# Will this change to a Trainium2 kernel pass its check?

The kernel runs 3 model parts in a row (beit, qwen317, starcoder3) on the 8 cores of one Trainium2 chip. It is written with Tile and Bass and kept as a source tree under src/, which a build step joins into one file. The check builds it, runs it in the instruction-level simulator with the race detector on, and compares the outputs with a reference. The source before the change passes.

## The change

~~~diff
--- a/src/sections/second.py
+++ b/src/sections/second.py
@@ -18,21 +18,19 @@
     mlp.turn_pe(k, Q, 1)
     mlp.down_pe(k, Q, 0, lambda: mlp.turn_pe(k, Q, 2))
     q_mlp.up_pe(k, 3)
+    q_mlp.up_pe(k, 4)
+    mlp.turn_pe(k, Q, 3)
     s_norm.sum_pe(k, 0)
-    q_mlp.up_pe(k, 4)
-    s_norm.total_pe(k, 0)
-    mlp.turn_pe(k, Q, 3)
-    q_mlp.up_pe(k, 5)
+    q_mlp.up_pe(k, 5, lambda: s_norm.total_pe(k, 0))
     mlp.turn_pe(k, Q, 4)
     mlp.down_pe(k, Q, 1, lambda: mlp.turn_pe(k, Q, 5))
     s_mlp.up_pe(k, 0)
     s_norm.rows_pe(k, 0)
     s_mlp.up_pe(k, 1)
-    s_norm.sum_pe(k, 1)
     mlp.turn_pe(k, S, 0)
-    s_mlp.up_pe(k, 2)
+    s_mlp.up_pe(k, 2, lambda: s_norm.sum_pe(k, 1))
+    mlp.turn_pe(k, S, 1)
     s_norm.total_pe(k, 1)
-    mlp.turn_pe(k, S, 1)
     mlp.down_pe(k, S, 0, lambda: mlp.turn_pe(k, S, 2))
     s_norm.rows_pe(k, 1)
 def act(k):
@@ -42,8 +40,8 @@
         q_mlp.up_act(k, u)
     mlp.down_act(k, Q, 0)
     q_mlp.up_act(k, 3)
+    q_mlp.up_act(k, 4)
     s_norm.out_act(k, 0)
-    q_mlp.up_act(k, 4)
     s_norm.root_act(k, 0)
     k.warm("Silu", 6)
     q_mlp.up_act(k, 5)
@@ -71,9 +69,9 @@
     mlp.order_dve(k, Q, 1)
     mlp.down_dve(k, Q, 0)
     q_mlp.up_dve(k, 3)
-    s_norm.out_dve(k, 0)
     q_mlp.up_dve(k, 4)
     mlp.turn_dve(k, Q, 3)
+    s_norm.out_dve(k, 0)
     s_norm.moments_dve(k, 0)
     s_norm.norm_dve(k, 0)
     q_mlp.up_dve(k, 5)
@@ -82,12 +80,12 @@
     s_norm.order_dve(k, 0)
     mlp.order_dve(k, S, 0)
     mlp.down_dve(k, Q, 1)
+    mlp.turn_dve(k, S, 0)
     s_norm.out_dve(k, 1)
-    mlp.turn_dve(k, S, 0)
+    mlp.turn_dve(k, S, 1)
     s_norm.moments_dve(k, 1)
+    mlp.turn_dve(k, S, 2)
     s_norm.norm_dve(k, 1)
-    mlp.turn_dve(k, S, 1)
-    mlp.turn_dve(k, S, 2)
     s_norm.order_dve(k, 1)
     mlp.order_dve(k, S, 1)
     mlp.down_dve(k, S, 0)
--- a/src/star/load.py
+++ b/src/star/load.py
@@ -18,7 +18,7 @@
     bias = k.ins["starcoder3_b_down"][:].rearrange("(j c) -> j c", j=8)
     out.append((k.sb("s_bd")[:], bias.unsqueeze(1).to_broadcast([8, 16, 384]), None))
     down = rows(k, "starcoder3_w_down")
-    windows = (("m_u", 4), ("p_in0", 16)), (("m_u", 5),), (("m_u", 6), ("p_in1", 16))
+    windows = (("m_u", 4), ("p_in0", 16)), (("m_u", 5),), (("m_u", 6),)
     for m in range(2 * CHUNKS):
         out.append((k.sb("s_wdown")[:, m, :], down[:, m, :], windows[m // 2]))
     assert len(out) == END - WUP
--- a/src/star/mlp.py
+++ b/src/star/mlp.py
@@ -11,7 +11,7 @@
     down, down_load, part, recv = "s_wdown", load.WDOWN, "s_part", "s_recv"
     unit, half, first, chunks, sent = 6, 2, 8, 6, 64
     before = 4
-def up_pe(k, u):
+def up_pe(k, u, halfway=None):
     nc, s, a, c, n = k.nc.tensor, k.sem, u // CHUNKS, u % CHUNKS, M.unit + u
     if a == 0:
         stream.landed(k, nc, load.WUP + c)
@@ -23,6 +23,8 @@
     nc.matmul(ps, k.sb("ones")[0:1, :], k.sb("s_bup")[0:1, c * CHUNK : (c + 1) * CHUNK], start=True, stop=False)
     for j in range(FT):
         ordered(k, M, a, j)
+        if halfway and j == FT // 2:
+            halfway()
         mm = nc.matmul(ps, k.sb(f"s_hx{a}")[:, j, :], k.sb("s_wup")[:, j, c * CHUNK : (c + 1) * CHUNK], start=False, stop=j == FT - 1)
     mm.then_inc(s["m_u"], 1)
 def up_act(k, u):
~~~

## Review

The diff drops the wait pair ("p_in1", 16) from the third window of src/star/load.py and reorders s_norm steps in src/sections/second.py. Which tiles do the loads of src/star/load.py write, and which windows gate the s_wdown pieces?

~~~text
$ cat -n src/star/load.py | sed -n '1,60p'
1	from src.beit.load import rows
2	from src.common.mlp import CHUNK, CHUNKS
3	from src.qwen.load import END as QWEN_END
4	WUP = QWEN_END
5	LATE = WUP + CHUNKS
6	BUP = LATE + 1
7	BDOWN = BUP + 1
8	WDOWN = BDOWN + 1
9	END = WDOWN + 2 * CHUNKS
10	LAST = 23
11	def loads(k):
12	    out, up = [], rows(k, "starcoder3_w_up")
13	    for c in range(CHUNKS):
14	        at = slice(c * CHUNK, (c + 1) * CHUNK)
15	        out.append((k.sb("s_wup")[:, 0:LAST, at], up[:, 0:LAST, at], (("u_m", 4), ("h2_in0", 16))))
16	    out.append((k.sb("s_wup")[:, LAST, :], up[:, LAST, :], (("x_p", 3),)))
17	    out.append((k.sb("s_bup")[0:1, :], k.ins["starcoder3_b_up"][:].unsqueeze(0), (("m_o", 8),)))
18	    bias = k.ins["starcoder3_b_down"][:].rearrange("(j c) -> j c", j=8)
19	    out.append((k.sb("s_bd")[:], bias.unsqueeze(1).to_broadcast([8, 16, 384]), None))
20	    down = rows(k, "starcoder3_w_down")
21	    windows = (("m_u", 4), ("p_in0", 16)), (("m_u", 5),), (("m_u", 6), ("p_in1", 16))
22	    for m in range(2 * CHUNKS):
23	        out.append((k.sb("s_wdown")[:, m, :], down[:, m, :], windows[m // 2]))
24	    assert len(out) == END - WUP
25	    return out
~~~

The s_wdown pieces are loaded in pairs under windows[m // 2]; the third pair, m 4 and 5, would keep the wait on m_u at 6 and lose p_in1 at 16. Which memory lies under s_wdown, and who increments or waits on p_in1 and m_u?

~~~text
$ grep -rnE 's_wdown|p_in|"m_u"|_wdown|s_hx|"s_wup"|q_wup|p_recv|p_part|"x_p"' src
src/qwen/mlp.py:8:    down, down_load, part, recv = "q_wdown", load.WDOWN, "q_part", "q_recv"
src/qwen/mlp.py:23:    mm.then_inc(s["m_u"], 1)
src/qwen/mlp.py:26:    nc.wait_ge(s["m_u"], u + 1)
src/qwen/plan.py:6:    weights, end = stack(W2, ("q_wqkv", (128, 16, 512), BF), ("q_wo", (128, 2, 2048), BF), ("q_wgu", (128, 3, 2, 16, 256), BF), ("q_wdown", (128, 6, 2048), BF))
src/qwen/load.py:22:    out += [(k.sb("q_wdown")[:, m, :], down[:, m, :], handed if m < 3 else joined) for m in range(6)]
src/qwen/oproj.py:7:SEMS = ("x_o", "x_ed", "x_ea", "x_p", "x_d", "x_sq")
src/qwen/oproj.py:43:    rows.add_up(k, k.bank(3), k.sb("q_recv_o")[:, a, :], FT).then_inc(s["x_p"], 1)
src/qwen/oproj.py:47:    nc.matmul(k.bank(3)[:, 256:272], k.sb("ones32")[:].to_broadcast([128, 128]), k.sb("r_tok")[:, a, 0:16], start=True, stop=True).then_inc(s["x_p"], 1)
src/qwen/oproj.py:50:    nc.wait_ge(s["x_p"], 2 * a + 1)
src/qwen/oproj.py:62:    nc.wait_ge(s["x_p"], 2 * a + 2)
src/sections/third.py:5:USED = ("spread", "ident", "ones", "m_hid", "m_tok", "s_hx1", "s_bup", "s_wup", "s_wdown", "s_part", "s_recv", "s_res", *FIRST_USED)
src/sections/second.py:9:FIRST_USED = ("q_hx0", "q_hx1", "m_tok", "s_hx0", "s_hx1", "s_bup", "q_recv", "q_y1T", "q_y1", "m_hid", "m_silu", "s_mom", "s_t", "s_h", "s_h_all", "s_wup", "s_wdown", "s_bd", "s_res", "s_part", "s_recv", "s_xa", "s_xb", "s_xr")
src/sections/second.py:10:USED = (*FIRST_USED, "b_y0", "ident", "pick", "ones", "ones32", "twos32", "eps5", "eps6", "warm", "vecs2", "b_y0T", "q_recv_o", "q_h2T", "q_h2_all", "q_wgu", "q_wdown", "q_part", "q_x1T",
src/common/mlp.py:4:SEMS = ("m_o", "m_u", "m_s", "m_h", "m_t", "m_e", "m_d", "m_ed", "m_ea", "p_sent")
src/common/mlp.py:5:REMOTE = ("p_in0", "p_in1", "p_in2", "p_in3")
src/common/mlp.py:74:    exchange.scatter(k, k.sb(M.recv)[:, a, :], k.sb(M.part)[:, a, :], "R (S q) c -> S (R q) c", f"p_in{M.half + a}", "p_sent")
src/beit/mlp.py:45:            mm = nc.matmul(k.bank(PAIR[a] + n), k.sb("b_hidT")[:, m, a * 128 : (a + 1) * 128], k.sb("b_wdown")[:, m, n * 512 : (n + 1) * 512], start=m == 0, stop=m == MT - 1)
src/beit/plan.py:6:                       ("b_wup", (128, 8, 512), BF), ("b_wdown", (128, 4, 1024), BF))
src/beit/load.py:27:    out.append((k.sb("b_wdown")[:], rows(k, "beit_w_down"), (("l_qe", 3 * TILES), ("l_ve", TILES))))
src/star/norm.py:11:    nc.wait_ge(s[f"p_in{a}"], exchange.LANDED)
src/star/mlp.py:10:    arrived, gathered, input, tiles, order = "h3_in", "s_h_all", "s_hx", FT, 8
src/star/mlp.py:11:    down, down_load, part, recv = "s_wdown", load.WDOWN, "s_part", "s_recv"
src/star/mlp.py:26:        mm = nc.matmul(ps, k.sb(f"s_hx{a}")[:, j, :], k.sb("s_wup")[:, j, c * CHUNK : (c + 1) * CHUNK], start=False, stop=j == FT - 1)
src/star/mlp.py:27:    mm.then_inc(s["m_u"], 1)
src/star/mlp.py:30:    nc.wait_ge(s["m_u"], n + 1)
src/star/mlp.py:40:    nc.wait_ge(s[f"p_in{2 + a}"], exchange.LANDED)
src/star/plan.py:5:    up, end = stack(W1, ("s_wup", (128, 24, 768), BF), ("s_bd", (128, 384), BF), ("s_res", (128, 2, 384), F32),
src/star/plan.py:10:    down, _ = stack(W2 + 24_576, ("s_wdown", (128, 6, 3072), BF))
src/star/plan.py:15:    inputs = stack(ACTS + 8_192, ("s_hx0", (128, 24, 128), BF), ("s_bup", (1, 768), BF))[0] + stack(ACTS, ("s_hx1", (128, 24, 128), BF))[0]
src/star/load.py:15:        out.append((k.sb("s_wup")[:, 0:LAST, at], up[:, 0:LAST, at], (("u_m", 4), ("h2_in0", 16))))
src/star/load.py:16:    out.append((k.sb("s_wup")[:, LAST, :], up[:, LAST, :], (("x_p", 3),)))
src/star/load.py:21:    windows = (("m_u", 4), ("p_in0", 16)), (("m_u", 5),), (("m_u", 6), ("p_in1", 16))
src/star/load.py:23:        out.append((k.sb("s_wdown")[:, m, :], down[:, m, :], windows[m // 2]))
~~~

The grep showed s_wdown at W2 + 24_576 (src/star/plan.py:10), q_wgu stacked on W2 in src/qwen/plan.py:6, m_u counted at src/qwen/mlp.py:23 and src/star/mlp.py:27, and p_in waits in src/star/norm.py:11. Hazard one: m 4 and 5 overwrite something p_in1 guarded. What else is stacked from W2 in src/qwen/plan.py?

~~~text
$ cat -n src/qwen/plan.py | sed -n '1,45p'
1	from src.common import mlp
2	from src.common.arena import stack
3	from src.common.kit import BF, F32
4	from src.common.layout import ACTS, TAIL, W1, W2
5	def plan():
6	    weights, end = stack(W2, ("q_wqkv", (128, 16, 512), BF), ("q_wo", (128, 2, 2048), BF), ("q_wgu", (128, 3, 2, 16, 256), BF), ("q_wdown", (128, 6, 2048), BF))
7	    assert end == ACTS
8	    early, end = stack(TAIL, ("q_ss", (16, 2), F32), ("q_ss_all", (128, 2), F32), ("q_cs", (128, 2, 2, 64), BF), ("q_gn", (128, 2, 128), BF))
9	    attn, end = stack(ACTS + 20_480, ("q_un", (128, 2, 512), F32), ("q_rope", (128, 4, 3, 64), F32), ("q_qk", (128, 2, 3, 128), BF), ("q_qkT", (128, 2, 3, 128), BF))
10	    assert end == ACTS + 30_720
11	    attn2, end = stack(ACTS + 34_816, ("q_junk", (128, 3, 128), BF), ("q_v", (128, 2, 128), BF), ("q_p", (128, 2, 2, 256), BF), ("q_pT", (128, 2, 4, 128), BF),
12	                       ("q_small", (128, 64), F32))
13	    assert end <= ACTS + 40_960
14	    attn3, end = stack(ACTS + 45_568, ("b_hg", (128, 2, 256), BF), ("q_mixT", (128, 2, 2, 128), BF))
15	    attn4, end = stack(ACTS + 49_152, ("q_tab", (128, 2, 4, 3, 64), F32))
16	    recv, end = stack(W1 + 35_328, ("q_recv_o", (128, 2, 2048), BF))
17	    assert end == W2
18	    recv2, _ = stack(W2, ("q_recv", (128, 2, 2048), BF))
19	    wide, _ = stack(ACTS, ("q_h_all", (128, 2, 8, 256), BF), ("q_h2_all", (128, 2, 8, 256), BF))
20	    turned = stack(ACTS + 8_192, ("q_hT0", (128, 16, 128), BF))[0] + stack(ACTS + 30_720, ("q_hT1", (128, 16, 128), BF))[0]
21	    inputs, _ = stack(ACTS + 28_672, ("q_hx0", (128, 16, 128), BF), ("q_hx1", (128, 16, 128), BF))
22	    tok, _ = stack(TAIL + 64, ("m_tok", (128, 2, 256), BF))
23	    part, _ = stack(ACTS, ("q_part", (128, 2, 2048), BF))
24	    acts, end = stack(ACTS + 40_960, ("q_x1T", (128, 2, 256), F32), ("q_h2T", (128, 2, 256), BF), ("q_y1T", (128, 2, 384), BF), ("q_y1", (128, 2, 256), BF),
25	                      *mlp.ROWS, ("r_sq", (128, 2, 256), F32), ("r_g", (128, 2, 384), F32), ("r_tok", (128, 2, 64), F32), ("r_rs", (128, 2, 16), F32),
26	                      ("s_mom", (128, 2, 48), F32), ("s_h", (128, 2, 384), BF))
27	    assert end <= ACTS + 58_880, end - ACTS
28	    return weights + early + attn + attn2 + attn3 + attn4 + recv + recv2 + wide + turned + inputs + tok + part + acts
~~~

The first grep placed s_wdown in src/star/plan.py:10 with width 6 by 3072 in BF, and gave no full list of its neighbours. Which other tiles of src/star/plan.py lie on W2 or on the bytes of the six s_wdown pieces, and where do s_norm's tiles s_xa and s_t lie?

~~~text
$ cat -n src/star/plan.py | sed -n '1,40p'
1	from src.common.arena import stack
2	from src.common.kit import BF, F32
3	from src.common.layout import ACTS, W1, W2
4	def plan():
5	    up, end = stack(W1, ("s_wup", (128, 24, 768), BF), ("s_bd", (128, 384), BF), ("s_res", (128, 2, 384), F32),
6	                    ("s_xa", (128, 256), BF), ("s_xb", (128, 384), BF), ("s_xr", (128, 2, 384), BF))
7	    assert end <= W2
8	    recv, end = stack(W2 + 8_192, ("s_recv", (128, 2, 3072), BF), ("s_y2", (128, 2, 384), BF), ("s_t", (128, 2, 256), F32))
9	    assert end <= W2 + 24_576
10	    down, _ = stack(W2 + 24_576, ("s_wdown", (128, 6, 3072), BF))
11	    outs, end = stack(W2 + 73_728, ("y2_sb0", (128, 8, 384), BF), ("y2_sb1", (128, 8, 384), BF))
12	    assert end <= ACTS
13	    wide, end = stack(ACTS + 16_384, ("s_h_all", (128, 2, 8, 384), BF), ("s_part", (128, 2, 3072), BF))
14	    assert end == ACTS + 40_960
15	    inputs = stack(ACTS + 8_192, ("s_hx0", (128, 24, 128), BF), ("s_bup", (1, 768), BF))[0] + stack(ACTS, ("s_hx1", (128, 24, 128), BF))[0]
16	    return up + recv + down + outs + wide + inputs
~~~

q_wgu spans W2+24_576 to W2+73_728 in chunks of 16_384, so s_wdown m 4 and 5, W2+49_152 to W2+61_440, lie on q_wgu chunks 1 and 2, with m_u as their reader count; s_recv and s_t lie below s_wdown. Hazard two: PE halfway inserts share banks. What does the src/common/mlp.py that the diff calls as mlp do with banks and semaphores?

~~~text
$ cat -n src/common/mlp.py | sed -n '1,80p'
1	from src.common import exchange, stream
2	from src.common.kit import ACT, BF
3	CHUNKS, CHUNK = 3, 256
4	SEMS = ("m_o", "m_u", "m_s", "m_h", "m_t", "m_e", "m_d", "m_ed", "m_ea", "p_sent")
5	REMOTE = ("p_in0", "p_in1", "p_in2", "p_in3")
6	ROWS = [("m_hid", (128, 2, 6, 128), BF), ("m_silu", (128, 2, CHUNK), BF)]
7	FIRST_BANK = 2
8	def order_dve(k, M, a):
9	    nc, s = k.nc.vector, k.sem
10	    nc.wait_ge(s[f"{M.arrived}{a}"], exchange.LANDED)
11	    if M.half and a:
12	        nc.wait_ge(s["p_sent"], M.sent)
13	    for g in range(M.tiles // 4):
14	        out = k.sb(f"{M.input}{a}")[:, 4 * g : 4 * g + 4, :].rearrange("p j (r q) -> p r j q", q=16)
15	        src = k.sb(M.gathered)[:, a, :, 64 * g : 64 * g + 64].rearrange("p r (j q) -> p r j q", q=16)
16	        nc.tensor_copy(out, src).then_inc(s["m_o"], 1)
17	def ordered(k, M, a, j):
18	    if j % 4 == 0:
19	        k.nc.tensor.wait_ge(k.sem["m_o"], M.order + M.tiles // 4 * a + j // 4 + 1)
20	def turn_pe(k, M, u):
21	    nc, s, n, a = k.nc.tensor, k.sem, M.unit + u, u // CHUNKS
22	    nc.wait_ge(s["m_h"], n + 1)
23	    nc.wait_ge(s["m_e"], n)
24	    if u % CHUNKS == 0:
25	        nc.wait_ge(s["m_ed"], (M.first + M.chunks * a) // 2)
26	    for m in range(2):
27	        t = nc.transpose(k.bank_bf(4)[:, m * 128 : (m + 1) * 128], k.sb("m_tok")[:, n % 2, m * 128 : (m + 1) * 128], k.sb("ident")[:])
28	    t.then_inc(s["m_t"], 1)
29	def turn_dve(k, M, u):
30	    nc, s, n, a, c = k.nc.vector, k.sem, M.unit + u, u // CHUNKS, u % CHUNKS
31	    nc.wait_ge(s["m_t"], n + 1)
32	    if c == 0 and M.half:
33	        nc.wait_ge(s["m_d"], M.before * (a + 1))
34	    nc.tensor_copy(k.sb("m_hid")[:, a, 2 * c : 2 * c + 2, :], k.bank_bf(4)[:, 0:CHUNK].rearrange("p (m t) -> p m t", m=2)).then_inc(s["m_e"], 1)
35	def down_pe(k, M, a, last_turn):
36	    nc, s = k.nc.tensor, k.sem
37	    for c in range(M.chunks):
38	        n = M.first + M.chunks * a + c
39	        if c >= 4:
40	            nc.wait_ge(s["m_ea" if c % 2 else "m_ed"], (n - 4) // 2 + 1)
41	        elif c == 0 and n:
42	            nc.wait_ge(s["m_ed"], n // 2)
43	            nc.wait_ge(s["m_ea"], n // 2)
44	        for m in range(6):
45	            if c == 0 and a == 0:
46	                stream.landed(k, nc, M.down_load + m)
47	            if c == 0 and m == 0:
48	                nc.wait_ge(s["m_e"], M.unit + CHUNKS * a + 2)
49	            if c == 0 and m == 4:
50	                last_turn()
51	                nc.wait_ge(s["m_e"], M.unit + CHUNKS * (a + 1))
52	            bank = FIRST_BANK if c == 0 else 4 + c % 4
53	            mm = nc.matmul(k.bank(bank), k.sb("m_hid")[:, a, m, :], k.sb(M.down)[:, m, c * 512 : (c + 1) * 512], start=m == 0, stop=m == 5)
54	        mm.then_inc(s["m_d"], 1)
55	def down_dve(k, M, a):
56	    empty(k, k.nc.vector, M, a, 0)
57	def down_act(k, M, a):
58	    empty(k, k.nc.scalar, M, a, 1)
59	def empty(k, engine, M, a, odd):
60	    s = k.sem
61	    if M.sent:
62	        engine.wait_ge(s["p_sent"], M.sent)
63	    for c in range(odd, M.chunks, 2):
64	        engine.wait_ge(s["m_d"], M.first + M.chunks * a + c + 1)
65	        out, ps = k.sb(M.part)[:, a, c * 512 : (c + 1) * 512], k.bank(4 + c % 4 if c else FIRST_BANK)
66	        if odd:
67	            engine.activation(out, ps, ACT.Copy).then_inc(s["m_ea"], 1)
68	        else:
69	            engine.tensor_copy(out, ps).then_inc(s["m_ed"], 1)
70	def down_pool(k, M, a):
71	    nc, s, n = k.nc.gpsimd, k.sem, M.first + M.chunks * (a + 1)
72	    nc.wait_ge(s["m_ed"], n // 2)
73	    nc.wait_ge(s["m_ea"], n // 2)
74	    exchange.scatter(k, k.sb(M.recv)[:, a, :], k.sb(M.part)[:, a, :], "R (S q) c -> S (R q) c", f"p_in{M.half + a}", "p_sent")
~~~

The plans put the s_norm tiles s_mom and s_h at ACTS + 40_960 upward and s_xa, s_xb and s_xr in W1. The diff moves sum_pe, total_pe, out_act, out_dve, moments_dve and norm_dve. Which banks, semaphores and waits does src/star/norm.py, named by the p_in grep, set in those steps?

~~~text
$ cat -n src/star/norm.py | sed -n '1,80p'
1	from src.common import exchange, rows
2	from src.common.consts import column
3	from src.common.counts import ROOT_STAR, STAT_STAR
4	from src.common.kit import ACT, ADD, FREE, MUL, SUB
5	from src.star.config import D, FT, WRAP
6	SEMS = ("f_p", "f_d", "f_sq", "f_x", "f_rows")
7	REMOTE = ("h3_in0", "h3_in1", "y1_in")
8	ROWS, RES = 256, 384
9	def sum_pe(k, a):
10	    nc, s = k.nc.tensor, k.sem
11	    nc.wait_ge(s[f"p_in{a}"], exchange.LANDED)
12	    nc.wait_ge(*((s["f_rows"], 2) if a else (s["root"], ROOT_STAR)))
13	    rows.add_up(k, k.bank(3), k.sb("q_recv")[:, a, :], WRAP).then_inc(s["f_p"], 1)
14	def out_dve(k, a):
15	    nc, s, y1 = k.nc.vector, k.sem, k.sb("q_y1T")[:, a, 0:256]
16	    nc.wait_ge(s["f_p"], 3 * a + 1)
17	    nc.tensor_tensor(y1, k.bank(3)[:, 0:256], k.sb("q_x1T")[:, a, :], ADD).then_inc(s["f_d"], 1)
18	    nc.wait_ge(s["f_d"], 8 * a + 1)
19	    tok = k.sb("r_tok")[:, a, :].rearrange("p (h s q) -> p s h q", h=2, q=16)
20	    halves = y1.rearrange("p (h n q) -> p h q n", h=2, q=16)
21	    nc.tensor_reduce(tok[:, 0, :, :], halves, axis=FREE, op=ADD)
22	    nc.wait_ge(s["f_sq"], a + 1)
23	    nc.tensor_reduce(tok[:, 1, :, :], k.sb("r_sq")[:, a, :].rearrange("p (h n q) -> p h q n", h=2, q=16), axis=FREE, op=ADD).then_inc(s["stat"], 1)
24	def out_act(k, a):
25	    nc, s = k.nc.scalar, k.sem
26	    nc.wait_ge(s["f_d"], 8 * a + 1)
27	    nc.activation(k.sb("r_sq")[:, a, :], k.sb("q_y1T")[:, a, 0:256], ACT.Square).then_inc(s["f_sq"], 1)
28	def order_dve(k, a):
29	    nc, s, y1 = k.nc.vector, k.sem, k.sb("q_y1T")[:, a, :]
30	    nc.tensor_copy(y1[:, 256:384], y1[:, 0:128]).then_inc(s["f_x"], 1)
31	    if a:
32	        nc.wait_ge(s["f_rows"], 2)
33	    nc.tensor_copy(k.sb("s_xa")[:].rearrange("p (t j q) -> p t j q", t=2, q=16), y1[:, 0:256].rearrange("p (j t q) -> p t j q", t=2, q=16))
34	    nc.wait_ge(s["f_x"], 2 * a + 1)
35	    nc.tensor_copy(k.sb("s_xb")[:].rearrange("p (t j q) -> p t j q", t=3, q=16), y1.rearrange("p (j t q) -> p t j q", t=3, q=16)).then_inc(s["f_x"], 1)
36	def rows_pe(k, a):
37	    nc, s, ps = k.nc.tensor, k.sem, k.bank_bf(3)
38	    nc.wait_ge(s["f_x"], 2 * a + 2)
39	    for n in range(5):
40	        src = k.sb("s_xa")[:, n * 128 : (n + 1) * 128] if n < 2 else k.sb("s_xb")[:, (n - 2) * 128 : (n - 1) * 128]
41	        t = nc.transpose(ps[:, n * 128 : (n + 1) * 128], src, k.sb("ident")[:])
42	    t.then_inc(s["f_p"], 1)
43	def total_pe(k, a):
44	    nc, s, tok = k.nc.tensor, k.sem, k.sb("r_tok")[:, a, :]
45	    nc.wait_ge(s["stat"], STAT_STAR + a + 1)
46	    nc.matmul(k.bank(3)[:, 256:288], k.sb("twos32")[:].to_broadcast([128, 128]), tok[:, 0:32], start=True, stop=False)
47	    nc.matmul(k.bank(3)[:, 256:288], k.sb("ones32")[:].to_broadcast([128, 128]), tok[:, 32:64], start=False, stop=True).then_inc(s["f_p"], 1)
48	def rows_act(k, a):
49	    nc, s = k.nc.scalar, k.sem
50	    nc.wait_ge(s["f_p"], 3 * a + 3)
51	    nc.activation(k.sb("q_y1")[:, a, :], k.bank_bf(3)[:, 0:ROWS], ACT.Copy).then_inc(s["f_rows"], 1)
52	    nc.activation(k.sb("s_xr")[:, a, :], k.bank_bf(3)[:, ROWS : ROWS + RES], ACT.Copy).then_inc(s["f_rows"], 1)
53	def rows_pool(k, a):
54	    k.nc.gpsimd.wait_ge(k.sem["f_rows"], 2 * a + 1)
55	    def place(rank):
56	        return k.y1_all[a * 128 + 16 * rank : a * 128 + 16 * rank + 16, :].rearrange("q (j c) -> j q c", j=8)
57	    exchange.to_first(k, [(place, k.sb("q_y1")[:, a, :])], "y1_in")
58	def moments_dve(k, a):
59	    nc, s, ps = k.nc.vector, k.sem, k.bank(3)
60	    mean, sq, var = (k.sb("s_mom")[:, a, n * 16 : (n + 1) * 16] for n in range(3))
61	    nc.wait_ge(s["f_p"], 3 * a + 2)
62	    nc.tensor_scalar(mean, ps[:, 256:272], 1.0 / D, 0.0, MUL, ADD).then_inc(s["f_d"], 1)
63	    nc.wait_ge(s["f_d"], 8 * a + 2)
64	    nc.tensor_tensor(sq, mean, mean, MUL).then_inc(s["f_d"], 1)
65	    nc.wait_ge(s["f_d"], 8 * a + 3)
66	    nc.scalar_tensor_tensor(var, ps[:, 272:288], 1.0 / D, sq, MUL, SUB).then_inc(s["f_d"], 1)
67	def root_act(k, a):
68	    nc, s = k.nc.scalar, k.sem
69	    nc.wait_ge(s["f_d"], 8 * a + 4)
70	    nc.activation(k.sb("r_rs")[:, a, :], k.sb("s_mom")[:, a, 32:48], ACT.Sqrt, bias=k.sb("eps5")[:]).then_inc(s["root"], 1)
71	def norm_dve(k, a):
72	    nc, s, rs, y1 = k.nc.vector, k.sem, k.sb("r_rs")[:, a, :], k.sb("q_y1T")[:, a, 0:256]
73	    t, g, h = k.sb("s_t")[:, a, :], k.sb("r_g")[:, a, :], k.sb("s_h")[:, a, :]
74	    nc.tensor_tensor(rows.tiles(t), rows.tiles(y1), rows.each_tile(k.sb("s_mom")[:, a, 0:16], WRAP), SUB).then_inc(s["f_d"], 1)
75	    nc.wait_ge(s["root"], ROOT_STAR + a + 1)
76	    nc.reciprocal(rs, rs).then_inc(s["flip"], 1)
77	    nc.wait_ge(s["flip"], ROOT_STAR + a + 1)
78	    nc.wait_ge(s["f_d"], 8 * a + 5)
79	    nc.tensor_tensor(rows.tiles(t), rows.tiles(t), rows.each_tile(rs, WRAP), MUL).then_inc(s["f_d"], 1)
80	    nc.wait_ge(s["f_d"], 8 * a + 6)
~~~

The diff hunks show only parts of the pe, act and dve lists in src/sections/second.py. What is the full order of the pe and act steps there, and of the dve steps up to line 80, including the head of the Q part, before the change?

~~~text
$ cat -n src/sections/second.py | sed -n '1,80p'
1	from src.beit import tail as b_tail
2	from src.common import exchange, mlp, stream
3	from src.qwen import mlp as q_mlp
4	from src.qwen import oproj as q_oproj
5	from src.star import load as s_load
6	from src.star import mlp as s_mlp
7	from src.star import norm as s_norm
8	Q, S = q_mlp.M, s_mlp.M
9	FIRST_USED = ("q_hx0", "q_hx1", "m_tok", "s_hx0", "s_hx1", "s_bup", "q_recv", "q_y1T", "q_y1", "m_hid", "m_silu", "s_mom", "s_t", "s_h", "s_h_all", "s_wup", "s_wdown", "s_bd", "s_res", "s_part", "s_recv", "s_xa", "s_xb", "s_xr")
10	USED = (*FIRST_USED, "b_y0", "ident", "pick", "ones", "ones32", "twos32", "eps5", "eps6", "warm", "vecs2", "b_y0T", "q_recv_o", "q_h2T", "q_h2_all", "q_wgu", "q_wdown", "q_part", "q_x1T",
11	        "r_sq", "r_g", "r_tok", "r_rs")
12	def pe(k):
13	    q_mlp.up_pe(k, 0, lambda: q_oproj.sum_pe(k, 1))
14	    q_oproj.square_pe(k, 1)
15	    q_mlp.up_pe(k, 1)
16	    mlp.turn_pe(k, Q, 0)
17	    q_mlp.up_pe(k, 2)
18	    mlp.turn_pe(k, Q, 1)
19	    mlp.down_pe(k, Q, 0, lambda: mlp.turn_pe(k, Q, 2))
20	    q_mlp.up_pe(k, 3)
21	    s_norm.sum_pe(k, 0)
22	    q_mlp.up_pe(k, 4)
23	    s_norm.total_pe(k, 0)
24	    mlp.turn_pe(k, Q, 3)
25	    q_mlp.up_pe(k, 5)
26	    mlp.turn_pe(k, Q, 4)
27	    mlp.down_pe(k, Q, 1, lambda: mlp.turn_pe(k, Q, 5))
28	    s_mlp.up_pe(k, 0)
29	    s_norm.rows_pe(k, 0)
30	    s_mlp.up_pe(k, 1)
31	    s_norm.sum_pe(k, 1)
32	    mlp.turn_pe(k, S, 0)
33	    s_mlp.up_pe(k, 2)
34	    s_norm.total_pe(k, 1)
35	    mlp.turn_pe(k, S, 1)
36	    mlp.down_pe(k, S, 0, lambda: mlp.turn_pe(k, S, 2))
37	    s_norm.rows_pe(k, 1)
38	def act(k):
39	    q_oproj.rows_act(k, 1)
40	    k.warm("Silu", 3)
41	    for u in (0, 1, 2):
42	        q_mlp.up_act(k, u)
43	    mlp.down_act(k, Q, 0)
44	    q_mlp.up_act(k, 3)
45	    s_norm.out_act(k, 0)
46	    q_mlp.up_act(k, 4)
47	    s_norm.root_act(k, 0)
48	    k.warm("Silu", 6)
49	    q_mlp.up_act(k, 5)
50	    mlp.down_act(k, Q, 1)
51	    s_norm.rows_act(k, 0)
52	    k.warm("Gelu_apprx_tanh", 4)
53	    for u in (0, 1):
54	        s_mlp.up_act(k, u)
55	    s_norm.out_act(k, 1)
56	    s_mlp.up_act(k, 2)
57	    s_norm.root_act(k, 1)
58	    k.warm("Gelu_apprx_tanh", 5)
59	    mlp.down_act(k, S, 0)
60	    s_norm.rows_act(k, 1)
61	def dve(k):
62	    mlp.order_dve(k, Q, 0)
63	    q_oproj.rows_dve(k, 1)
64	    q_oproj.norm_dve(k, 1)
65	    q_mlp.up_dve(k, 0)
66	    q_mlp.up_dve(k, 1)
67	    mlp.turn_dve(k, Q, 0)
68	    q_mlp.up_dve(k, 2)
69	    mlp.turn_dve(k, Q, 1)
70	    mlp.turn_dve(k, Q, 2)
71	    mlp.order_dve(k, Q, 1)
72	    mlp.down_dve(k, Q, 0)
73	    q_mlp.up_dve(k, 3)
74	    s_norm.out_dve(k, 0)
75	    q_mlp.up_dve(k, 4)
76	    mlp.turn_dve(k, Q, 3)
77	    s_norm.moments_dve(k, 0)
78	    s_norm.norm_dve(k, 0)
79	    q_mlp.up_dve(k, 5)
80	    mlp.turn_dve(k, Q, 4)
~~~

The diff adds the halfway argument to up_pe in src/star/mlp.py and calls q_mlp.up_pe with it. Which bank does up_pe of src/qwen/mlp.py accumulate in, does it take that argument, and when does it run it?

~~~text
$ cat -n src/qwen/mlp.py | sed -n '1,50p'
1	from src.common import stream
2	from src.common.kit import ACT, MUL
3	from src.common.mlp import CHUNK, CHUNKS, ordered
4	from src.qwen import load
5	from src.qwen.config import FT
6	class M:
7	    arrived, gathered, input, tiles, order = "h2_in", "q_h2_all", "q_hx", FT, 0
8	    down, down_load, part, recv = "q_wdown", load.WDOWN, "q_part", "q_recv"
9	    unit, half, first, chunks, sent = 0, 0, 0, 4, 32
10	def up_pe(k, u, halfway=None):
11	    nc, s, a, c = k.nc.tensor, k.sem, u // CHUNKS, u % CHUNKS
12	    if a == 0:
13	        stream.landed(k, nc, load.GATE_UP[2 * c])
14	        stream.landed(k, nc, load.GATE_UP[2 * c + 1])
15	    if u >= 2:
16	        nc.wait_ge(s["m_h"], u - 1)
17	    for j in range(FT):
18	        ordered(k, M, a, j)
19	        if halfway and j == FT // 2:
20	            halfway()
21	        ps = k.bank(u % 2).rearrange("p (n c) -> p n c", n=2)
22	        mm = nc.matmul(ps, k.sb(f"q_hx{a}")[:, j, :], k.sb("q_wgu")[:, c, :, j, :], start=j == 0, stop=j == FT - 1)
23	    mm.then_inc(s["m_u"], 1)
24	def up_act(k, u):
25	    nc, s = k.nc.scalar, k.sem
26	    nc.wait_ge(s["m_u"], u + 1)
27	    if u >= 2:
28	        nc.wait_ge(s["m_h"], u - 1)
29	    nc.activation(k.sb("m_silu")[:, u % 2, :], k.bank(u % 2)[:, 0:CHUNK], ACT.Silu).then_inc(s["m_s"], 1)
30	def up_dve(k, u):
31	    nc, s = k.nc.vector, k.sem
32	    nc.wait_ge(s["m_s"], u + 1)
33	    if u >= 2:
34	        nc.wait_ge(s["m_t"], u - 1)
35	    nc.tensor_tensor(k.sb("m_tok")[:, u % 2, :], k.bank(u % 2)[:, CHUNK : 2 * CHUNK], k.sb("m_silu")[:, u % 2, :], MUL).then_inc(s["m_h"], 1)
~~~

The diff runs sum_pe(k, 1) at the middle of the accumulation of up_pe(k, 2) in src/star/mlp.py. Which bank does that accumulation use, which waits stand before it, and which steps of act and DVE read it?

~~~text
$ cat -n src/star/mlp.py | sed -n '1,60p'
1	from src.common import exchange, stream
2	from src.common.kit import ACT, ADD
3	from src.common.mlp import CHUNK, CHUNKS, ordered
4	from src.star import load
5	from src.star.config import FT
6	SEMS = ("z_b", "z_p", "z_y")
7	REMOTE = ("y2_in0", "y2_in1")
8	BLOCK = 384
9	class M:
10	    arrived, gathered, input, tiles, order = "h3_in", "s_h_all", "s_hx", FT, 8
11	    down, down_load, part, recv = "s_wdown", load.WDOWN, "s_part", "s_recv"
12	    unit, half, first, chunks, sent = 6, 2, 8, 6, 64
13	    before = 4
14	def up_pe(k, u):
15	    nc, s, a, c, n = k.nc.tensor, k.sem, u // CHUNKS, u % CHUNKS, M.unit + u
16	    if a == 0:
17	        stream.landed(k, nc, load.WUP + c)
18	        stream.landed(k, nc, load.LATE)
19	    if u == 0:
20	        stream.landed(k, nc, load.BUP)
21	    nc.wait_ge(s["m_h"], n - 1)
22	    ps = k.bank(n % 2)[:, 0:CHUNK]
23	    nc.matmul(ps, k.sb("ones")[0:1, :], k.sb("s_bup")[0:1, c * CHUNK : (c + 1) * CHUNK], start=True, stop=False)
24	    for j in range(FT):
25	        ordered(k, M, a, j)
26	        mm = nc.matmul(ps, k.sb(f"s_hx{a}")[:, j, :], k.sb("s_wup")[:, j, c * CHUNK : (c + 1) * CHUNK], start=False, stop=j == FT - 1)
27	    mm.then_inc(s["m_u"], 1)
28	def up_act(k, u):
29	    nc, s, n = k.nc.scalar, k.sem, M.unit + u
30	    nc.wait_ge(s["m_u"], n + 1)
31	    nc.wait_ge(s["m_t"], n - 1)
32	    nc.activation(k.sb("m_tok")[:, n % 2, :], k.bank(n % 2)[:, 0:CHUNK], ACT.Gelu_apprx_tanh).then_inc(s["m_h"], 1)
33	def bias_pool(k, a):
34	    nc, s = k.nc.gpsimd, k.sem
35	    stream.landed(k, nc, load.BDOWN)
36	    nc.wait_ge(s["f_rows"], 2 * a + 2)
37	    nc.tensor_tensor(k.sb("s_res")[:, a, :], k.sb("s_xr")[:, a, :], k.sb("s_bd")[:], ADD).then_inc(s["z_b"], 1)
38	def sum_pe(k, a):
39	    nc, s, recv = k.nc.tensor, k.sem, k.sb("s_recv")[:, a, :]
40	    nc.wait_ge(s[f"p_in{2 + a}"], exchange.LANDED)
41	    nc.wait_ge(*((s["z_y"], 1) if a else (s["f_rows"], 4)))
42	    for j in range(8):
43	        sel = k.sb("spread")[:, 112 - 16 * j : 240 - 16 * j]
44	        mm = nc.matmul(k.bank(3)[:, 0:BLOCK], sel, recv[:, j * BLOCK : (j + 1) * BLOCK], start=j == 0, stop=j == 7)
45	    mm.then_inc(s["z_p"], 1)
46	def rows_dve(k, a):
47	    nc, s = k.nc.vector, k.sem
48	    nc.wait_ge(s["z_b"], a + 1)
49	    nc.wait_ge(s["z_p"], a + 1)
50	    nc.tensor_tensor(k.sb("s_y2")[:, a, :], k.bank(3)[:, 0:BLOCK], k.sb("s_res")[:, a, :], ADD).then_inc(s["z_y"], 1)
51	def rows_pool(k, a):
52	    k.nc.gpsimd.wait_ge(k.sem["z_y"], a + 1)
53	    exchange.to_first(k, [(lambda rank: k.sb(f"y2_sb{a}")[:, rank, :], k.sb("s_y2")[:, a, :])], f"y2_in{a}")
~~~

src/star/mlp.py uses banks n % 2 with m_h ahead, while sum_pe, total_pe and rows_pe use bank 3, so the halfway inserts share no bank with the open accumulation. Hazard three, from stream.landed in src/star/mlp.py:17: how does src/common/stream.py assign queues and semaphores to the loads, and could the missing p_in1 wait let two loads share a count?

~~~text
$ cat -n src/common/stream.py | sed -n '1,70p'
1	from src.common.sems import RING
2	RUN = 512
3	def names():
4	    return [f"ring{n}" for n in range(RING)]
5	def issue(k, loads, first, first_short=1 << 30):
6	    sp = k.nc.sync
7	    for n, (out, src, credit) in enumerate(loads, first):
8	        if n >= RING:
9	            sp.wait_ge(k.sem[f"ring{n % RING}"], 16 * (n // RING))
10	        long = n >= first_short and len(src.shape) == 2 and src.shape[1] > RUN
11	        for name, count in credit or ():
12	            sp.wait_ge(k.sem[name], count)
13	        sp.dma_start(out=out, in_=src, max_dma_last_dim=RUN if long else None).then_inc(k.sem[f"ring{n % RING}"], 16)
14	def landed(k, engine, n):
15	    engine.wait_ge(k.sem[f"ring{n % RING}"], 16 * (n // RING + 1))
~~~

src/common/stream.py:8-13 makes load n wait until the previous load on its ring lane has landed, so the counts stay separate without p_in1. The open hazard is the bytes under s_wdown m 4 and 5, W2+49_152 to W2+61_440. Which lines of src place tiles by W2, TAIL or ACTS, beyond the two plans read?

~~~text
$ grep -rnE 'stack\(|\bW2\b|\bW1\b =|b_y0"|vecs2"|stream\.issue|^RING|LANDED =|^(def|    def) (sp|sync|pool)\b|down_pool|out_pool|def add_up|ROOT_STAR =|STAT_STAR =' src
src/qwen/plan.py:4:from src.common.layout import ACTS, TAIL, W1, W2
src/qwen/plan.py:6:    weights, end = stack(W2, ("q_wqkv", (128, 16, 512), BF), ("q_wo", (128, 2, 2048), BF), ("q_wgu", (128, 3, 2, 16, 256), BF), ("q_wdown", (128, 6, 2048), BF))
src/qwen/plan.py:8:    early, end = stack(TAIL, ("q_ss", (16, 2), F32), ("q_ss_all", (128, 2), F32), ("q_cs", (128, 2, 2, 64), BF), ("q_gn", (128, 2, 128), BF))
src/qwen/plan.py:9:    attn, end = stack(ACTS + 20_480, ("q_un", (128, 2, 512), F32), ("q_rope", (128, 4, 3, 64), F32), ("q_qk", (128, 2, 3, 128), BF), ("q_qkT", (128, 2, 3, 128), BF))
src/qwen/plan.py:11:    attn2, end = stack(ACTS + 34_816, ("q_junk", (128, 3, 128), BF), ("q_v", (128, 2, 128), BF), ("q_p", (128, 2, 2, 256), BF), ("q_pT", (128, 2, 4, 128), BF),
src/qwen/plan.py:14:    attn3, end = stack(ACTS + 45_568, ("b_hg", (128, 2, 256), BF), ("q_mixT", (128, 2, 2, 128), BF))
src/qwen/plan.py:15:    attn4, end = stack(ACTS + 49_152, ("q_tab", (128, 2, 4, 3, 64), F32))
src/qwen/plan.py:16:    recv, end = stack(W1 + 35_328, ("q_recv_o", (128, 2, 2048), BF))
src/qwen/plan.py:17:    assert end == W2
src/qwen/plan.py:18:    recv2, _ = stack(W2, ("q_recv", (128, 2, 2048), BF))
src/qwen/plan.py:19:    wide, _ = stack(ACTS, ("q_h_all", (128, 2, 8, 256), BF), ("q_h2_all", (128, 2, 8, 256), BF))
src/qwen/plan.py:20:    turned = stack(ACTS + 8_192, ("q_hT0", (128, 16, 128), BF))[0] + stack(ACTS + 30_720, ("q_hT1", (128, 16, 128), BF))[0]
src/qwen/plan.py:21:    inputs, _ = stack(ACTS + 28_672, ("q_hx0", (128, 16, 128), BF), ("q_hx1", (128, 16, 128), BF))
src/qwen/plan.py:22:    tok, _ = stack(TAIL + 64, ("m_tok", (128, 2, 256), BF))
src/qwen/plan.py:23:    part, _ = stack(ACTS, ("q_part", (128, 2, 2048), BF))
src/qwen/plan.py:24:    acts, end = stack(ACTS + 40_960, ("q_x1T", (128, 2, 256), F32), ("q_h2T", (128, 2, 256), BF), ("q_y1T", (128, 2, 384), BF), ("q_y1", (128, 2, 256), BF),
src/main.py:43:        rows, end = arena.stack(CONSTS, *consts.rows())
src/sections/third.py:24:def pool(k):
src/sections/third.py:26:    mlp.down_pool(k, S, 1)
src/sections/third.py:28:def sp(k):
src/sections/first.py:111:def pool(k):
src/sections/first.py:119:        b_mlp.down_pool(k, a)
src/sections/first.py:129:def sp(k):
src/sections/first.py:130:    stream.issue(k, b_load.first_loads(k), 0)
src/sections/first.py:133:    stream.issue(k, b_load.loads(k, k.nc.sync.partition_id()), b_load.SMALL)
src/sections/first.py:135:    stream.issue(k, q_load.loads(k), b_load.END, b_load.END)
src/sections/second.py:10:USED = (*FIRST_USED, "b_y0", "ident", "pick", "ones", "ones32", "twos32", "eps5", "eps6", "warm", "vecs2", "b_y0T", "q_recv_o", "q_h2T", "q_h2_all", "q_wgu", "q_wdown", "q_part", "q_x1T",
src/sections/second.py:94:def pool(k):
src/sections/second.py:97:    mlp.down_pool(k, Q, 0)
src/sections/second.py:99:    mlp.down_pool(k, Q, 1)
src/sections/second.py:103:    mlp.down_pool(k, S, 0)
src/sections/second.py:106:def sp(k):
src/sections/second.py:108:    stream.issue(k, s_load.loads(k), s_load.WUP, s_load.WUP)
src/common/arena.py:17:def stack(offset, *rows):
src/common/mlp.py:70:def down_pool(k, M, a):
src/common/counts.py:2:ROOT_LN1, ROOT_LN2, ROOT_QIN, ROOT_QK, ROOT_QMLP, ROOT_STAR = 0, 5, 6, 8, 10, 12
src/common/counts.py:3:STAT_LN1, STAT_LN2, STAT_QMLP, STAT_STAR = 0, 5, 6, 8
src/common/rows.py:1:def add_up(k, ps, recv, tiles):
src/common/consts.py:31:def pool(k):
src/common/layout.py:2:W1 = 3_328
(67 lines in all)
~~~

The last result gave the q_ tiles' offsets and pool, sp and down_pool line numbers, but not where b_y0 of the USED tuple in src/sections/second.py lies. From that tuple, src/sections/second.py:94 and the moved norm steps: where are the b_ tiles stacked, in which order does pool send, and where is h3_in raised?

~~~text
$ grep -rnE 'b_tail\.|"b_y0|s_norm\.\w+_pool|mlp\.down_pool|s_mlp\.\w+_pool|W2 \+|^W2|h3_in|stack\(.*"b_|"p_in1|"p_in0' src
src/qwen/plan.py:14:    attn3, end = stack(ACTS + 45_568, ("b_hg", (128, 2, 256), BF), ("q_mixT", (128, 2, 2, 128), BF))
src/qwen/oproj.py:51:    y0 = k.sb("b_y0T")[:, a, :].unsqueeze(1).to_broadcast([128, 2, 128])
src/main.py:31:LOCAL = [*stream.names(), *counts.SEMS, *consts.SEMS, *b_load.SEMS, *b_fold.SEMS, *b_ln1.SEMS, *b_attn.SEMS, *b_oproj.SEMS, *b_mlp.SEMS, *b_tail.SEMS,
src/main.py:33:REMOTE = [*b_attn.REMOTE, *b_oproj.REMOTE, *b_mlp.REMOTE, *b_tail.REMOTE, *q_oproj.REMOTE, *mlp.REMOTE, *s_norm.REMOTE, *s_mlp.REMOTE]
src/sections/third.py:25:    s_mlp.rows_pool(k, 0)
src/sections/third.py:26:    mlp.down_pool(k, S, 1)
src/sections/first.py:25:            b_tail.reduce_pe(k, a - 2)
src/sections/first.py:27:            b_tail.square_pe(k, a - 3)
src/sections/first.py:30:        b_tail.reduce_pe(k, a)
src/sections/first.py:49:        b_tail.rows_pe(k, a)
src/sections/first.py:60:            b_tail.square_act(k, a - 2)
src/sections/first.py:62:            b_tail.square_out(k, a - 3)
src/sections/first.py:75:        b_tail.rows_act(k, a)
src/sections/first.py:87:            b_tail.reduce_dve(k, a - 2)
src/sections/first.py:88:            b_tail.gain_dve(k, a - 2)
src/sections/first.py:97:        b_tail.reduce_dve(k, a)
src/sections/first.py:119:        b_mlp.down_pool(k, a)
src/sections/first.py:121:            b_tail.early_pool(k, a - 2)
src/sections/first.py:123:            b_tail.square_pool(k, a - 3)
src/sections/fourth.py:9:    s_mlp.rows_pool(k, 1)
src/sections/second.py:10:USED = (*FIRST_USED, "b_y0", "ident", "pick", "ones", "ones32", "twos32", "eps5", "eps6", "warm", "vecs2", "b_y0T", "q_recv_o", "q_h2T", "q_h2_all", "q_wgu", "q_wdown", "q_part", "q_x1T",
src/sections/second.py:96:    b_tail.rows_pool(k)
src/sections/second.py:97:    mlp.down_pool(k, Q, 0)
src/sections/second.py:98:    s_norm.norm_pool(k, 0)
src/sections/second.py:99:    mlp.down_pool(k, Q, 1)
src/sections/second.py:100:    s_norm.rows_pool(k, 0)
src/sections/second.py:101:    s_mlp.bias_pool(k, 0)
src/sections/second.py:102:    s_norm.norm_pool(k, 1)
src/sections/second.py:103:    mlp.down_pool(k, S, 0)
src/sections/second.py:104:    s_norm.rows_pool(k, 1)
src/sections/second.py:105:    s_mlp.bias_pool(k, 1)
src/common/mlp.py:5:REMOTE = ("p_in0", "p_in1", "p_in2", "p_in3")
src/common/layout.py:3:W2 = W1 + 43_520
src/common/layout.py:4:ACTS = W2 + 98_304
src/beit/tail.py:30:    nc.tensor_tensor(k.sb("b_y0T")[:, a, :], tmp.rearrange("p j q -> p (j q)"), k.sb("b_xbT")[:, a, :, :].rearrange("p j q -> p (j q)"), ADD).then_inc(s["t_d"], 1)
src/beit/tail.py:34:    nc.activation(k.sb("b_ysq")[:, a, :], k.sb("b_y0T")[:, a, :], ACT.Square).then_inc(s["t_a"], 1)
src/beit/tail.py:51:        op = nc.tensor_tensor(rows.tiles(out[:, n, :]), rows.tiles(k.sb("b_y0T")[:, a, :]), rows.each_token(column(k, "qwen317_g_a", 8 * n, 8), 8), MUL)
src/beit/tail.py:65:    nc.transpose(k.bank_bf(a % 2)[:, 0:128], k.sb("b_y0T")[:, a, :], k.sb("ident")[:]).then_inc(s["t_p"], 1)
src/beit/tail.py:69:    nc.activation(k.sb("b_y0")[:, a, :], k.bank_bf(a % 2)[:, 0:128], ACT.Copy).then_inc(s["t_a"], 1)
src/beit/tail.py:75:    exchange.to_first(k, [(place(a), k.sb("b_y0")[:, a, :]) for a in range(TILES)], "y0_in")
(58 lines in all)
~~~

The last result showed, among the pool steps at src/sections/second.py:96-105, norm_pool 0, down_pool Q 1, norm_pool 1 and down_pool S 0 in this order. It did not show where b_y0 is stacked, nor where h3_in is raised; both stay open, weighed as low risk, as do src/star/norm.py after line 80 and sp line 107. Does the changed kernel pass the check?

## Verdict

1. The change moves PE, ACT and DVE steps, runs total_pe 0 and sum_pe 1 inside up_pe, and drops p_in1 from the last s_wdown window.
2. Overwrite: s_wdown m 4 and 5 cover W2+49_152 to W2+61_440. q_wgu starts at W2+24_576 in chunks of 16_384, so they meet chunks 1 and 2, last read by up_pe 4 and 5. The kept wait m_u 6 (qwen/mlp.py:23) covers both. q_recv ends at W2+8_192 and s_t below W2+24_576, so p_in1 guarded no byte of theirs. The b_y0 offset was not read: open, low risk.
3. Counts: stream.py:8-13 lets a ring lane take a load after the previous one landed. f_p order stays sum, total, rows.
4. Banks: the open sums use banks 1 and 0; sum_pe and total_pe use bank 3. sum_pe 1 keeps f_rows 2.
5. Blocking, the main risk: DVE now runs turn S 2 before norm 1. PE's turn S 2 lies in down_pe S 0, behind total_pe 1, whose stat comes from out_dve 1, earlier on DVE. It needs m_h 9 from up_act 2, behind out_act 1, and s_wdown loads, whose windows need no norm 1. Likewise turn Q 3 needs m_h 4, given before; total_pe 0 needs out_dve 0, fed by sum_pe 0 before up 5. No cycle.
6. Open: norm_dve after line 80 and sp line 107 were not read; likely harmless.

Forecast: passes.

## The check

~~~text
tile_stack_beit_qwen317_starcoder3.py: 37 modules, 1739 lines
Relative error of output 0 in the simulator: 3.366e-03
Relative error of output 1 in the simulator: 4.791e-03
Relative error of output 2 in the simulator: 5.373e-03
1 passed
~~~

## What the pass rests on

The check passed with 1 passed and errors of 3.366e-03 to 5.373e-03, so the changed kernel is safe as simulated. With p_in1 gone, the third window in src/star/load.py rests on m_u 6. Does the check fail when that last wait is taken from s_wdown m 4 and 5 too?

The wait on m_u at 6 holds the loads of s_wdown m 4 and 5 until up_pe 5 has finished reading q_wgu chunk 2, whose bytes from W2+57_344 lie under s_wdown m 5 (W2+55_296 to W2+61_440). Without it the sync queue has last waited for m_u at 5, which covers the reads of chunks 0 and 1 by up_pe 3 and 4 but not those of chunk 2 by up_pe 5, so the load can write bytes that the matmuls of up_pe 5 read with no order between them.

~~~diff
--- a/src/star/load.py
+++ b/src/star/load.py
@@ -18,7 +18,7 @@
     bias = k.ins["starcoder3_b_down"][:].rearrange("(j c) -> j c", j=8)
     out.append((k.sb("s_bd")[:], bias.unsqueeze(1).to_broadcast([8, 16, 384]), None))
     down = rows(k, "starcoder3_w_down")
-    windows = (("m_u", 4), ("p_in0", 16)), (("m_u", 5),), (("m_u", 6),)
+    windows = (("m_u", 4), ("p_in0", 16)), (("m_u", 5),), None
     for m in range(2 * CHUNKS):
         out.append((k.sb("s_wdown")[:, m, :], down[:, m, :], windows[m // 2]))
     assert len(out) == END - WUP
~~~

The check likely fails with a RaceCondition from the race detector between the load of s_wdown m 5 and the q_wgu reads of up_pe 5.

~~~text
tile_stack_beit_qwen317_starcoder3.py: 37 modules, 1739 lines
E   concourse.bass_interp.WorkerRaceCondition: Worker process crashed during simulation: 1 (exit code 1), 2 (exit code 1), 3 (exit code 1), 4 (exit code 1), 5 (exit code 1), 6 (exit code 1), 7 (exit code 1), 8 (exit code 1)
E   Worker 1 raised bass_rust.RaceCondition: Single-core race (core 0)
E   WRITE(timed_kernel/s_wdown_213) without proper synchronization with prior op READ(timed_kernel/q_wgu_164) which is PE instruction #831, but this WRITE is only synchronized with PE instructions through #812. The current op is SDMA packets on HWDGE queue of SP (qSPDynamicHW) engines 0,1,2,3,4,5,6,7,8,9,10,11,12,13,14,15 (#62 on engine 0).
E   Prior Instruction I-2350 :  PE Matmult wait:S[m_o]>=5 out=[dt.float32@psum_all_set+512:[[4096, 128], [1, 512]]] in=[dt.bfloat16@timed_kernel/q_wgu_164_set+16384:[[24576, 128], [4096, 2], [1, 256]], dt.bfloat16@timed_kernel/q_hx1_189_set:[[2048, 128], [1, 128]]] start_tensor_calc=True stop_tensor_calc=False tile_size=(128, 128) tile_position=(0, 0)  layer=timed_kernel
E   Current Instruction I-1871 :  SP DMACopy wait:S[ring0]>=128 out=[dt.bfloat16@timed_kernel/s_wdown_213_set+15360:[[18432, 128], [256, 12], [1, 256]]] in=[dt.bfloat16@starcoder3_w_down_set+1966080:[[3072, 128], [256, 12], [1, 256]]] queue=qSPDynamicHW mode=Copy oob_is_err=True cce_op=AluOpType.bypass single_packet=False ant_dge_precooked=True  update:S[ring0]+=16 layer=timed_kernel
E   Prior READ AP: PhysicalAccessPattern(ap=[[24576, 128], [4096, 2], [1, 256]], offset=16384, dtype=dt.bfloat16, dynamic_ap_info=None, memref='timed_kernel/q_wgu_164', memsetref='timed_kernel/q_wgu_164_set', shape_register=None, bass_ap=None)
E   Current WRITE AP: PhysicalAccessPattern(ap=[[18432, 128], [256, 12], [1, 256]], offset=15360, dtype=dt.bfloat16, dynamic_ap_info=None, memref='timed_kernel/s_wdown_213', memsetref='timed_kernel/s_wdown_213_set', shape_register=None, bass_ap=None)
E   Shadow view of prior READ:1400
E   Shadow view of current WRITE:1567
E   Prior Instruction Traceback:
E     File "test_sim_stack_beit_qwen317_starcoder3.py", line 1161, in test_tile_stack_beit_qwen317_starcoder3
E       _rtest()
E     File "test_sim_stack_beit_qwen317_starcoder3.py", line 867, in test_tile_stack_beit_qwen317_starcoder3
E       _ret = tile_stack_beit_qwen317_starcoder3_kernel(tc, ins, outs)
E     File "src/main.py:62, in tile_stack_beit_qwen317_starcoder3_kernel
E       sections_second__pe(k)
E     File "src/sections/second.py:24, in sections_second__pe
E       qwen_mlp__up_pe(k, 5, lambda: star_norm__total_pe(k, 0))
E     File "src/qwen/mlp.py:22, in qwen_mlp__up_pe
E       mm = nc.matmul(ps, k.sb(f"q_hx{a}")[:, j, :], k.sb("q_wgu")[:, c, :, j, :], start=j == 0, stop=j == qwen_config__FT - 1)
E   Current Instruction Traceback:
E     File "test_sim_stack_beit_qwen317_starcoder3.py", line 1161, in test_tile_stack_beit_qwen317_starcoder3
E       _rtest()
E     File "test_sim_stack_beit_qwen317_starcoder3.py", line 867, in test_tile_stack_beit_qwen317_starcoder3
E       _ret = tile_stack_beit_qwen317_starcoder3_kernel(tc, ins, outs)
E     File "src/main.py:61, in tile_stack_beit_qwen317_starcoder3_kernel
E       sections_second__sp(k)
E     File "src/sections/second.py:106, in sections_second__sp
E       common_stream__issue(k, star_load__loads(k), star_load__WUP, star_load__WUP)
E     File "src/common/stream.py:13, in common_stream__issue
E       sp.dma_start(out=out, in_=src, max_dma_last_dim=common_stream__RUN if long else None).then_inc(k.sem[f"ring{n % common_sems__RING}"], 16)
E   caused by RuntimeError: in instruction I-1871: OpDebugInfo(OpDebugInfoData { op_name: None, tensorizer_id: None, filename: Some("tile_stack_beit_qwen317_starcoder3.py"), lineno: Some(198), bass_funcname: Some("common_stream__issue"), kernel_name: Some("test_tile_stack_beit_qwen317_starcoder3:timed_kernel"), 
E   (The other workers' errors are in this exception's `raised`, and on stderr.)
1 failed
~~~

## Why

In src/star/load.py the change drops p_in1 at 16 from the third s_wdown window but keeps m_u at 6. By the plans, s_wdown piece 5 overlaps q_wgu chunk 2, and the last matmul of up_pe 5 in src/qwen/mlp.py raises m_u to 6, so the load follows those reads. The changed kernel passed; with the third window set to None, the race detector reported a RaceCondition between the piece 5 load on the SP queue and the first matmul of up_pe 5. The runs do not isolate the moved steps or the halfway calls, and no run shows what p_in1 was for. In these runs, the load of s_wdown piece 5 over q_wgu chunk 2 held where its window kept m_u at 6, with or without p_in1, and raced where that window was None.

Read before the verdict: src/star/load.py:1-60, src/qwen/plan.py:1-45, src/star/plan.py:1-40, src/common/mlp.py:1-80, src/star/norm.py:1-80, src/sections/second.py:1-80, src/qwen/mlp.py:1-50, src/star/mlp.py:1-60, src/common/stream.py:1-70.
